# Will this change to a Trainium2 kernel pass its check?

The kernel runs 3 model parts in a row (vith, stable3, phimoe) on the 8 cores of one Trainium2 chip. It is written with Tile and Bass and kept as a source tree under src/, which a build step joins into one file. The check builds it, runs it in the instruction-level simulator with the race detector on, and compares the outputs with a reference. The source before the change passes.

## The change

~~~diff
--- a/src/common/consts.py
+++ b/src/common/consts.py
@@ -1,4 +1,4 @@
-from src.common.types import AX, BF, EPS, F32, NEG, OP
+from src.common.types import AX, BF, EPS, F32, I32, NEG, ONE, OP
 COLS = {"g_a": (0, 10), "b_a": (10, 10), "g_m": (20, 10), "b_m": (30, 10), "b_up": (40, 5), "g_s": (45, 20), "b_s": (65, 20), "g_p": (85, 16), "b_p": (101, 16)}
 TENSORS = {
     "eye": (0, (128, 128), BF, 0, 8),
@@ -24,7 +24,9 @@
     pool.affine_select(t.eye[:], t.zero[:], pattern=[[-1, 128]], compare_op=OP.not_equal, fill=1.0, base=0, channel_multiplier=1).then_inc(s.cst, 1)
     pool.affine_select(t.low[:], t.zero[:], pattern=[[-1, 128]], compare_op=OP.is_ge, fill=NEG, base=0, channel_multiplier=1)
     pool.affine_select(t.lowT[:], t.zero[:], pattern=[[1, 128]], compare_op=OP.is_ge, fill=NEG, base=0, channel_multiplier=-1)
-    pool.memset(t.qk[:], 1.0).then_inc(s.cst, 1)
+    for heads, pair in ((slice(0, 2), 0), (slice(2, 4), ONE)):
+        pool.memset(t.qk[:, :, heads, 80:82].bitcast(I32), pair)
+    pool.memset(t.qk[:, :, :, 82:].bitcast(I32), 0).then_inc(s.cst, 1)
     pool.affine_select(t.upper[:], t.zero[:], pattern=[[-1, 128]], compare_op=OP.is_ge, fill=1.0, base=0, channel_multiplier=1)
     pool.memset(t.one_all[:], 1.0).then_inc(s.cst, 1)
     dve.memset(t.eps[:, 0:1], EPS)
@@ -33,6 +35,7 @@
     dve.memset(t.sel[:], 0.0)
     dve.memset(t.rows4[:], 0.0)
     dve.memset(t.bcol[:], 0.0)
+    dve.memset(t.bcol_a[:], 0.0)
     dve.memset(t.v[:, :, :, 80:81], 1.0).then_inc(s.cst_d, 1)
 def make_sel(k):
     t, s, dve = k.t, k.s, k.dve
--- a/src/common/sections.py
+++ b/src/common/sections.py
@@ -1,6 +1,6 @@
 TILES = {
     "first": (
-        "eye low lowT one_row sel cols colf eps st mv rcp upper one_all zero b_qkv row_qkv hT xn w_raw w_qkv xs qk v "
+        "eye low lowT one_row sel cols colf eps st mv rcp upper one_all zero b_qkv row_qkv bcol_a hT xn w_raw w_qkv xs qk v "
         "qkT P w_o w_up w_down own b_o b_down xo got mix mT h2 h2T x1 all2 hid0 hid1 part0 part1 part2 inbox y0 n1 nT row3 "
         "bcol rows4 angles raw3 w3 tmp3 alln hn w_o3 gates gates_f chosen chosen_b count route pick pick_g back gates_all "
         "chosen_all w_gate0 w_gate1 w_gate1b w_upm cs sn P3a0 P3a1 P3b0 P3b1 part3 qkT3 qk3 v3 mix3 inbox3 mT3 rot turn "
--- a/src/common/sems.py
+++ b/src/common/sems.py
@@ -3,7 +3,7 @@
     "d_full", "d_free",
     "mark",
     "cst", "cst_d",
-    "colf", "wsc", "wsq",
+    "colf", "wsc", "wsv",
     "n_st", "n_ag", "n_sd", "n_rs", "n_xn",
     "rv",
     "cb_a", "cb_d",
--- a/src/common/types.py
+++ b/src/common/types.py
@@ -1,6 +1,7 @@
 from concourse import mybir
 BF, F32 = mybir.dt.bfloat16, mybir.dt.float32
 FN, OP, AX = mybir.ActivationFunctionType, mybir.AluOpType, mybir.AxisListType
+I32, ONE = mybir.dt.int32, 0x3F80
 EPS, SCALE, NEG = 1e-6, 0.111803399, -(2.0**100)
 ALL = [list(range(8))]
 
--- a/src/stable3/attend.py
+++ b/src/stable3/attend.py
@@ -36,5 +36,5 @@
     pe.wait_ge(s.d_free, max(d - 1, 0))
     pieces = [(sums[:, h, :], tile(weights_of(k, i, h // 2), h % 2, j), T.v3[:, j, h, :], j == 0, j == i) for h in range(HEADS) for j in range(i + 1)]
     multiply(k, pieces).then_inc(s.d_full, 1)
-    return weigh(k, d, 2 + i, sums, 4, T.mix3[:, i, :320].rearrange("p (h e) -> p h e", e=80))
+    return weigh(k, d, 4 + i, sums, 4, T.mix3[:, i, :320].rearrange("p (h e) -> p h e", e=80))
 
--- a/src/stable3/qkv.py
+++ b/src/stable3/qkv.py
@@ -1,10 +1,8 @@
-from concourse import mybir
 from src.common.exchange import GAIN
 from src.common.flip import blocks
 from src.common.stream import N
-from src.common.types import OP
+from src.common.types import I32, ONE, OP
 from src.stable3.config import HEADS, KT
-I32, ONE = mybir.dt.int32, 0x3F80
 def order_tokens(k, g):
     s, T = k.s, k.t
     k.pool.wait_ge((s.r_n1, s.r_n2)[g], GAIN)
--- a/src/vith/attend.py
+++ b/src/vith/attend.py
@@ -1,30 +1,36 @@
 from src.common.flip import blocks
 from src.common.softmax import exp_scores, lift, neg_max, weigh
 from src.common.types import AX
-def row_max(k, h, i, d, after_a):
+def queries(n):
+    return n // 2, n % 2, slice(n % 2 * 384, n % 2 * 384 + 384)
+def row_max(k, n, i, d, after_a):
     T, ps = k.t, k.pd[d % 2]
+    h, u, _ = queries(n)
+    i += 3 * u
     k.pe.wait_ge(k.s.a_free, after_a)
-    pieces = [(ps[:, u, :384], T.qkT[:80, h, i * 128 : i * 128 + 128], T.qkT[:80, 2 + h, u * 384 : u * 384 + 384], True, True) for u in range(2)]
+    pieces = [(ps[:, x, :384], T.qkT[:, h, i * 128 : i * 128 + 128], T.qkT[:, 2 + h, x * 384 : x * 384 + 384], True, True) for x in range(2)]
     return neg_max(k, d, pieces, ps[:, :, :384], T.qk[:, i, h, 80:81], AX.XY)
-def lift_half(k, h, u, d, after):
+def lift_part(k, n, d, after):
     T, out = k.t, blocks(k.pd[d % 2], 3, 128)
+    h, u, cols = queries(n)
     rows = [T.qk[:, 3 * u + i, h, :] for i in range(3)]
-    return lift(k, d, after, out, rows, out[:81].rearrange("p i n -> p (i n)"), T.qkT[:81, h, u * 384 : u * 384 + 384])
-def weights(k, h, j, a, after):
+    return lift(k, d, max(after, d - 1), out, rows, out.rearrange("p i n -> p (i n)"), T.qkT[:, h, cols])
+def weights(k, n, j, a, after):
     T, ps = k.t, k.pa[a % 2]
+    h, _, cols = queries(n)
     k.pe.wait_ge(k.s.d_free, after)
-    pieces = [(ps[:, u, :384], T.qkT[:81, 2 + h, j * 128 : j * 128 + 128], T.qkT[:81, h, u * 384 : u * 384 + 384], True, True) for u in range(2)]
-    return exp_scores(k, a, pieces, [(T.P[:, h, j].rearrange("p (u n) -> p u n", u=2), ps[:, :, :384])])
-def values(k, h, js, d, after_a):
+    pieces = [(ps[:, x, :384], T.qkT[:, 2 + h, j * 256 + x * 128 : j * 256 + x * 128 + 128], T.qkT[:, h, cols], True, True) for x in range(2)]
+    return exp_scores(k, a, pieces, [(T.P[:, h, 2 * j : 2 * j + 2, cols], ps[:, :, :384])])
+def values(k, n, d, after_a):
     s, T, pe = k.s, k.t, k.pe
-    sums = k.pd[d % 2][:, 0, :486].rearrange("p (i e) -> p i e", e=81)
+    h, u, _ = queries(n)
+    sums = k.pd[d % 2][:, 0, :243].rearrange("p (i e) -> p i e", e=81)
     pe.wait_ge(s.a_free, after_a)
     pe.wait_ge(s.d_free, max(d - 1, 0))
-    for j in js:
-        for i in range(6):
-            op = pe.matmul(sums[:, i, :], T.P[:, h, j, i * 128 : i * 128 + 128], T.v[:, j, h, :], start=j == 0 and i == 0, stop=j == 5, skip_group_check=True)
-    if js[-1] < 5:
-        return d
+    for j in range(6):
+        for i in range(3):
+            lo = (3 * u + i) * 128
+            op = pe.matmul(sums[:, i, :], T.P[:, h, j, lo : lo + 128], T.v[:, j, h, :], start=j == 0 and i == 0, stop=j == 5, skip_group_check=True)
     op.then_inc(s.d_full, 1)
-    return weigh(k, d, h, sums, 6, T.mix[:, :, h * 80 : h * 80 + 80])
+    return weigh(k, d, n, sums, 3, T.mix[:, 3 * u : 3 * u + 3, h * 80 : h * 80 + 80])
 
--- a/src/vith/load.py
+++ b/src/vith/load.py
@@ -12,18 +12,22 @@
         load(k, f"x{i}", t.xs[:, i], I["vith_x"][i * 128 : i * 128 + 128, :])
     def w(n):
         load(k, f"w_{n}", t.w_raw[:, "qkv".index(n)], I[f"vith_w_{n}"].rearrange("(p j) n -> p j n", p=128))
+    def b(n):
+        row(k, f"b_{n}", t.b_qkv[:, "qkv".index(n)], I[f"vith_b_{n}"])
     x(0)
     x(1)
     column(k, "g_a", I["vith_g_a"])
     column(k, "b_a", I["vith_b_a"])
-    for n in "kv":
-        w(n)
-    for n in "kv":
-        row(k, f"b_{n}", t.b_qkv[:, "qkv".index(n)], I[f"vith_b_{n}"])
-    for i in range(2, 6):
-        x(i)
-    row(k, "b_q", t.b_qkv[:, 0], I["vith_b_q"])
     w("q")
+    w("k")
+    b("q")
+    b("k")
+    x(2)
+    x(3)
+    w("v")
+    b("v")
+    x(4)
+    x(5)
 def second(k):
     t, I = k.t, k.ins
     k.pid = k.sp.partition_id()
--- a/src/vith/order.py
+++ b/src/vith/order.py
@@ -17,83 +17,70 @@
     stable3_load.early(k)
     load.third(k)
     consts.make(k)
-    warm.start(k, 80)
+    warm.start(k, 70)
+    warm.table(k, FN.Exp)
     consts.make_sel(k)
     for t in range(2):
         embed.stats(k, t)
-    for t in range(2):
-        embed.center(k, t, 0)
+    embed.center(k, 0, 0)
+    prep.bias_columns(k)
     prep.to_float(k, 0, 20, N["b_a"], 1)
-    prep.scale_weights(k, k.dve, "kv", range(6), k.s.wsc)
-    prep.scale_weights(k, k.act, "kv", range(6, 10), k.s.wsc)
+    prep.scale_weights(k, k.dve, "qk", range(6), k.s.wsc)
+    prep.scale_weights(k, k.act, "qk", range(6, 10), k.s.wsc)
     exchange.hello(k)
+    embed.center(k, 1, 0)
+    embed.stats(k, 2)
     a = d = 0
-    flipped, held = [], []
+    flipped, rows = [], []
     for t in range(TILES):
         a = embed.flip_tile(k, t, a)
         flipped.append(a)
-        if 0 < t < 5:
+        if t == 0:
+            a = bias = prep.bias_row(k, "qk", a)
+        if t + 3 < TILES:
+            embed.stats(k, t + 3)
+        if 0 < t < TILES - 1:
             embed.center(k, t + 1, flipped[t - 1])
-        if t == 4:
-            prep.scale_weights(k, k.dve, "q", range(10), k.s.wsq)
-        if t in (0, 4):
-            part = "q" if t else "kv"
-            d = prep.bias_row(k, part, d)
-            prep.bias_row_out(k, part, d - 1)
+        if t >= 2:
+            a = qkv.columns(k, t - 2, a, rows[t - 2])
         if t >= 1:
-            a = qkv.project(k, "kv", t - 1, a, flipped[t - 1])
-            held.append(a)
-        if t + 2 < 6:
-            embed.stats(k, t + 2)
-        if t >= 2:
-            a = qkv.columns(k, "kv", t - 2, a, held[t - 2])
+            a = qkv.project(k, "qk", t - 1, a, max(bias, flipped[t - 1]))
+            rows.append(a)
+        if t == 1:
+            prep.scale_weights(k, k.act, "v", range(10), k.s.wsv)
+        if t == 2:
+            a = prep.bias_row(k, "v", a)
+        if t >= 3:
+            a = qkv.project(k, "v", t - 3, a, a)
     out_proj.add_bias(k)
-    a = qkv.project(k, "kv", 5, a, flipped[5])
-    held.append(a)
-    a = qkv.columns(k, "kv", 4, a, held[4])
-    a = qkv.project(k, "q", 0, a, 0)
-    a = qkv.columns(k, "kv", 5, a, held[5])
+    a = qkv.columns(k, 4, a, rows[4])
+    a = qkv.project(k, "qk", 5, a, flipped[5])
+    a = qkv.project(k, "v", 3, a, 0)
+    a = qkv.columns(k, 5, a, a - 1)
     return a, d
-MAXIMA = {1: [(0, 0)], 2: [(0, 1)], 3: [(0, 2), (1, 0)], 4: [(0, 3), (1, 1)], 5: [(0, 4)]}
 def attention(k, a, d):
-    cols = []
-    for t in range(TILES):
-        rows = a if t else a - 1
-        if t < 5:
-            a = qkv.project(k, "q", t + 1, a, 0)
-        a = qkv.columns(k, "q", t, a, rows)
-        cols.append(a)
-        for h, i in MAXIMA.get(t, []):
-            d = attend.row_max(k, h, i, d, cols[t - 1])
-        if t == 4:
-            d = attend.lift_half(k, 0, 0, d, d - 1)
-    warm.table(k, FN.Exp)
-    d = attend.row_max(k, 0, 5, d, a)
-    d = attend.row_max(k, 1, 2, d, a)
-    first = d = attend.lift_half(k, 0, 1, d, d - 1)
-    d = attend.row_max(k, 1, 3, d, a)
-    prep.to_float(k, 20, 45, N["b_down"], 2)
-    weights.bias_columns(k)
-    prep.to_float(k, 45, 117, N["b_p"], 3)
-    for j in range(3):
-        a = attend.weights(k, 0, j, a, first)
-        if j < 2:
-            d = attend.row_max(k, 1, 4 + j, d, a - 1)
-    d = attend.lift_half(k, 1, 0, d, d - 1)
-    a = attend.weights(k, 0, 3, a, first)
-    second = d = attend.lift_half(k, 1, 1, d, d - 1)
-    for j in range(4, 6):
-        a = attend.weights(k, 0, j, a, first)
-    held = a
-    for j in range(6):
-        a = attend.weights(k, 1, j, a, second)
-        if j < 3:
-            d = attend.values(k, 0, (2 * j, 2 * j + 1), d, held)
-        elif j == 3:
-            d = attend.values(k, 1, (0, 1, 2), d, a - 1)
-        else:
-            d = attend.values(k, 1, (j - 1,), d, a - 1)
-    d = attend.values(k, 1, (5,), d, a)
+    cols, sums, held = a, None, None
+    for i in range(3):
+        d = attend.row_max(k, 0, i, d, cols)
+        if i < 2:
+            a = qkv.project(k, "v", 4 + i, a, 0)
+    for n in range(4):
+        scored = d
+        if n < 3:
+            d = attend.row_max(k, n + 1, 0, d, cols)
+        d = lifted = attend.lift_part(k, n, d, scored)
+        if n:
+            d = attend.values(k, n - 1, d, held)
+        for j in range(3):
+            a = attend.weights(k, n, j, a, lifted)
+            if n < 3 and j < 2:
+                d = attend.row_max(k, n + 1, j + 1, d, cols)
+        held = a
+        if n == 2:
+            prep.to_float(k, 20, 45, N["b_down"], 2)
+            weights.bias_columns(k)
+            prep.to_float(k, 45, 117, N["b_p"], 3)
+    d = attend.values(k, 3, d, held)
     return a, d
 def owner(k, a, d):
     out_proj.send_mix(k, d)
--- a/src/vith/out_proj.py
+++ b/src/vith/out_proj.py
@@ -8,7 +8,6 @@
     for n in ("b_o", *(f"own{i}" for i in range(6))):
         pool.wait_ge(s.ld[N[n] % 16], 16 * (N[n] // 16 + 1))
     pool.wait_ge(s.n_xn, 6)
-    pool.wait_ge(s.wsq, 1)
     pool.tensor_tensor(T.xo[:], T.own[:], T.b_o[:], OP.add).then_inc(s.xo, 1)
 def send_mix(k, after_d):
     k.pool.wait_ge(k.s.hello, GAIN)
--- a/src/vith/plan.py
+++ b/src/vith/plan.py
@@ -1,7 +1,8 @@
 from src.common.types import BF, F32
 TENSORS = {
     "b_qkv": (2848, (1, 3, 160), BF, 0, 0),
-    "row_qkv": (3808, (1, 3, 160), BF, 0, 0),
+    "row_qkv": (3808, (128, 3, 160), BF, 0, 0),
+    "bcol_a": (4768, (128, 10, 32), BF, 0, 0),
     "hT": (16384, (128, 10, 768), BF, 0, 0),
     "xn": (31744, (128, 2, 1280), BF, 0, 0),
     "w_raw": (44544, (128, 3, 10, 160), BF, 0, 0),
@@ -35,7 +36,7 @@
     "n1": (186496, (96, 1280), BF, 3, 5),
     "nT": (189056, (128, 2, 10, 32), BF, 3, 6),
 }
-FIRST = ["x0", "x1", "g_a", "b_a", "w_k", "w_v", "b_k", "b_v", "x2", "x3", "x4", "x5", "b_q", "w_q"]
+FIRST = ["x0", "x1", "g_a", "b_a", "w_q", "w_k", "b_q", "b_k", "x2", "x3", "w_v", "b_v", "x4", "x5"]
 SECOND = [f"own{t}" for t in range(6)] + ["g_m", "b_m", "b_up", "b_o", "b_down"]
 W_O = ["w_o0", "w_o1"]
 THIRD = ["w_up", "w_down"]
--- a/src/vith/prep.py
+++ b/src/vith/prep.py
@@ -1,7 +1,7 @@
 from src.common.consts import COLS, col
 from src.common.stream import N
 from src.common.types import FN, OP
-PARTS = {"q": slice(0, 1), "kv": slice(1, 3)}
+PARTS = {"qk": slice(0, 2), "v": slice(2, 3)}
 def to_float(k, lo, hi, last, count):
     for i in range(max(last - 15, 0), last + 1):
         k.dve.wait_ge(k.s.ld[i % 16], 16 * (i // 16 + 1))
@@ -17,21 +17,22 @@
         else:
             op = eng.tensor_scalar(out, raw, col(k, "g_a", j), None, OP.mult)
     op.then_inc(sem, 1)
-def bias_row(k, part, d):
-    s, t, pe = k.s, k.t, k.pe
-    out = k.pd[d % 2][:1, 0, : 160 * len(part)]
-    for n in ("b_a", *(f"w_{n}" for n in part)):
-        pe.wait_ge(s.ld[N[n] % 16], 16 * (N[n] // 16 + 1))
-    pe.wait_ge(s.d_free, max(d - 1, 0))
+def bias_columns(k):
+    lo = COLS["b_a"][0]
+    k.dve.tensor_copy(k.t.bcol_a[:, :, 0], k.t.cols[:, lo : lo + 10])
+def bias_row(k, part, a):
+    s, t, pe, act, slot = k.s, k.t, k.pe, k.act, k.pa[a % 2]
+    n = 160 * len(part)
+    for x in (*(f"w_{x}" for x in part), *(f"b_{x}" for x in part)):
+        pe.wait_ge(s.ld[N[x] % 16], 16 * (N[x] // 16 + 1))
+    pe.wait_ge(s.colf, 1)
+    pe.wait_ge(s.a_free, max(a - 1, 0))
     for j in range(10):
-        op = pe.matmul(out, t.cols[:, COLS["b_a"][0] + j : COLS["b_a"][0] + j + 1], t.w_raw[:, PARTS[part], j], start=j == 0, stop=j == 9)
-    op.then_inc(s.d_full, 1)
-    return d + 1
-def bias_row_out(k, part, d):
-    s, dve = k.s, k.dve
-    for n in part:
-        dve.wait_ge(s.ld[N[f"b_{n}"] % 16], 16 * (N[f"b_{n}"] // 16 + 1))
-    dve.wait_ge(s.d_full, d + 1)
-    out, b = (x[:, PARTS[part]].rearrange("p s n -> p (s n)") for x in (k.t.row_qkv, k.t.b_qkv))
-    dve.tensor_tensor(out, k.pd[d % 2][:1, 0, : 160 * len(part)], b, OP.add).then_inc(s.d_free, 1)
+        rows = slice(32 * (j % 4), 32 * (j % 4) + 32)
+        pe.matmul(slot[rows, 0, :n], t.bcol_a[:, j, :], t.w_raw[:, PARTS[part], j], start=j < 4, stop=j > 5 and j != 8)
+    b = t.b_qkv[:, PARTS[part]].rearrange("p s n -> p (s n)")
+    pe.matmul(slot[:32, 0, :n], t.eye[:1, :32], b, start=False, stop=True).then_inc(s.a_full, 1)
+    act.wait_ge(s.a_full, a + 1)
+    act.copy(t.row_qkv[:, PARTS[part]].rearrange("p s n -> p (s n)"), slot[:, 0, :n]).then_inc(s.a_free, 1)
+    return a + 1
 
--- a/src/vith/qkv.py
+++ b/src/vith/qkv.py
@@ -5,29 +5,23 @@
     s, T, pe, act = k.s, k.t, k.pe, k.act
     out = k.pa[a % 2][:, 0, : 160 * len(part)]
     pe.wait_ge(s.a_free, max(a - 1, after_a))
-    pe.wait_ge(s.wsc if part == "kv" else s.wsq, 2 if part == "kv" else 1)
+    pe.wait_ge(s.wsc if part == "qk" else s.wsv, 2 if part == "qk" else 1)
     for j in range(KT):
         pe.matmul(out, T.hT[:, j, t * 128 : t * 128 + 128], T.w_qkv[:, PARTS[part], j], start=j == 0, stop=False)
-    pe.wait_ge(s.d_free, 1 if part == "kv" else 2)
-    pe.matmul(out, T.one_row[:], T.row_qkv[:, PARTS[part]].rearrange("p s n -> p (s n)"), start=False, stop=True).then_inc(s.a_full, 1)
+    pe.matmul(out, T.rows4[:], T.row_qkv[:, PARTS[part]].rearrange("p s n -> p (s n)"), start=False, stop=True).then_inc(s.a_full, 1)
     act.wait_ge(s.cst, 3)
     act.wait_ge(s.a_full, a + 1)
     heads = out.rearrange("p (h e) -> p h e", e=80)
-    if part == "kv":
-        act.copy(T.qk[:, t, 2:, :80], heads[:, :2])
-        act.copy(T.v[:, t, :, :80], heads[:, 2:]).then_inc(s.a_free, 1)
-    else:
-        act.copy(T.qk[:, t, :2, :80], heads).then_inc(s.a_free, 1)
+    act.copy(T.qk[:, t, :, :80] if part == "qk" else T.v[:, t, :, :80], heads).then_inc(s.a_free, 1)
     return a + 1
-def columns(k, part, t, a, after_a):
+def columns(k, t, a, after_a):
     s, T = k.s, k.t
-    h0 = 2 if part == "kv" else 0
-    out = blocks(k.pa[a % 2], 2, 128)
+    out = blocks(k.pa[a % 2], 4, 128)
     k.pe.wait_ge(s.a_free, max(a - 1, after_a))
-    for i in range(2):
-        op = k.pe.transpose(out[:, i, :], T.qk[:, t, h0 + i, :], T.eye[:])
+    for i in range(4):
+        op = k.pe.transpose(out[:, i, :], T.qk[:, t, i, :], T.eye[:])
     op.then_inc(s.a_full, 1)
     k.act.wait_ge(s.a_full, a + 1)
-    k.act.copy(T.qkT[:81, h0 : h0 + 2, t * 128 : t * 128 + 128], out[:81]).then_inc(s.a_free, 1)
+    k.act.copy(T.qkT[:, :, t * 128 : t * 128 + 128], out).then_inc(s.a_free, 1)
     return a + 1
 
~~~

## Review

The change rewrites the vith order of projections, bias rows and attention. What does src/vith/order.py hold before the change, and what runs before the changed blocks?

~~~text
$ cat -n src/vith/order.py | sed -n '1,80p'
1	from src.common import consts, exchange, warm
2	from src.common.stream import N
3	from src.common.types import FN
4	from src.phimoe import load as phimoe_load
5	from src.phimoe import route
6	from src.stable3 import load as stable3_load
7	from src.stable3 import qkv as qkv3
8	from src.stable3 import weights
9	from src.vith import attend, embed, finish, load, mlp, norm2, out_proj, prep, qkv
10	from src.vith.config import GROUPS, HID, TILES
11	def front(k):
12	    load.first(k)
13	    load.second(k)
14	    stable3_load.small(k)
15	    phimoe_load.early(k)
16	    load.output(k)
17	    stable3_load.early(k)
18	    load.third(k)
19	    consts.make(k)
20	    warm.start(k, 80)
21	    consts.make_sel(k)
22	    for t in range(2):
23	        embed.stats(k, t)
24	    for t in range(2):
25	        embed.center(k, t, 0)
26	    prep.to_float(k, 0, 20, N["b_a"], 1)
27	    prep.scale_weights(k, k.dve, "kv", range(6), k.s.wsc)
28	    prep.scale_weights(k, k.act, "kv", range(6, 10), k.s.wsc)
29	    exchange.hello(k)
30	    a = d = 0
31	    flipped, held = [], []
32	    for t in range(TILES):
33	        a = embed.flip_tile(k, t, a)
34	        flipped.append(a)
35	        if 0 < t < 5:
36	            embed.center(k, t + 1, flipped[t - 1])
37	        if t == 4:
38	            prep.scale_weights(k, k.dve, "q", range(10), k.s.wsq)
39	        if t in (0, 4):
40	            part = "q" if t else "kv"
41	            d = prep.bias_row(k, part, d)
42	            prep.bias_row_out(k, part, d - 1)
43	        if t >= 1:
44	            a = qkv.project(k, "kv", t - 1, a, flipped[t - 1])
45	            held.append(a)
46	        if t + 2 < 6:
47	            embed.stats(k, t + 2)
48	        if t >= 2:
49	            a = qkv.columns(k, "kv", t - 2, a, held[t - 2])
50	    out_proj.add_bias(k)
51	    a = qkv.project(k, "kv", 5, a, flipped[5])
52	    held.append(a)
53	    a = qkv.columns(k, "kv", 4, a, held[4])
54	    a = qkv.project(k, "q", 0, a, 0)
55	    a = qkv.columns(k, "kv", 5, a, held[5])
56	    return a, d
57	MAXIMA = {1: [(0, 0)], 2: [(0, 1)], 3: [(0, 2), (1, 0)], 4: [(0, 3), (1, 1)], 5: [(0, 4)]}
58	def attention(k, a, d):
59	    cols = []
60	    for t in range(TILES):
61	        rows = a if t else a - 1
62	        if t < 5:
63	            a = qkv.project(k, "q", t + 1, a, 0)
64	        a = qkv.columns(k, "q", t, a, rows)
65	        cols.append(a)
66	        for h, i in MAXIMA.get(t, []):
67	            d = attend.row_max(k, h, i, d, cols[t - 1])
68	        if t == 4:
69	            d = attend.lift_half(k, 0, 0, d, d - 1)
70	    warm.table(k, FN.Exp)
71	    d = attend.row_max(k, 0, 5, d, a)
72	    d = attend.row_max(k, 1, 2, d, a)
73	    first = d = attend.lift_half(k, 0, 1, d, d - 1)
74	    d = attend.row_max(k, 1, 3, d, a)
75	    prep.to_float(k, 20, 45, N["b_down"], 2)
76	    weights.bias_columns(k)
77	    prep.to_float(k, 45, 117, N["b_p"], 3)
78	    for j in range(3):
79	        a = attend.weights(k, 0, j, a, first)
80	        if j < 2:
~~~

The lines showed front() and the start of the old attention(), with kv first and q later; front() calls embed, prep and qkv. What do the stat, center and flip steps wait for and write in src/vith/embed.py?

~~~text
$ cat -n src/vith/embed.py | sed -n '1,70p'
1	from src.common import norm
2	from src.common.flip import blocks, flip
3	from src.common.stream import N
4	ROWS = slice(0, 128)
5	def stats(k, t):
6	    n = N[f"x{t}"]
7	    k.dve.wait_ge(k.s.ld[n % 16], 16 * (n // 16 + 1))
8	    norm.root(k, t, ROWS, norm.part(k, t, k.t.xs[:, t], ROWS, 1280, range(4)))
9	def center(k, t, after_a):
10	    k.dve.wait_ge(k.s.a_full, after_a)
11	    norm.center(k, t, k.t.xs[:, t], ROWS, k.t.xn[:, t % 2])
12	def flip_tile(k, t, a):
13	    s, pe, act = k.s, k.pe, k.act
14	    pe.wait_ge(s.n_xn, t + 1)
15	    pe.wait_ge(s.a_free, max(a - 1, 0))
16	    slot = k.pa[a % 2]
17	    for u in range(2):
18	        op = flip(k, blocks(slot[:, u : u + 1], 5, 128), k.t.xn[:, t % 2], ROWS, range(5 * u, 5 * u + 5), 10)
19	    op.then_inc(s.a_full, 1)
20	    act.wait_ge(s.a_full, a + 1)
21	    for u in range(2):
22	        op = act.copy(k.t.hT[:, 5 * u : 5 * u + 5, t * 128 : t * 128 + 128], blocks(slot[:, u : u + 1], 5, 128))
23	    op.then_inc(s.a_free, 1)
24	    return a + 1
~~~

The first lines showed front() calling consts.make and consts.make_sel after the loads. Which engine writes zero, eye, qk, rows4 and the other constants in src/common/consts.py, and where do cst and cst_d increase?

~~~text
$ cat -n src/common/consts.py | sed -n '1,70p'
1	from src.common.types import AX, BF, EPS, F32, NEG, OP
2	COLS = {"g_a": (0, 10), "b_a": (10, 10), "g_m": (20, 10), "b_m": (30, 10), "b_up": (40, 5), "g_s": (45, 20), "b_s": (65, 20), "g_p": (85, 16), "b_p": (101, 16)}
3	TENSORS = {
4	    "eye": (0, (128, 128), BF, 0, 8),
5	    "low": (256, (128, 128), BF, 0, 8),
6	    "lowT": (512, (128, 128), BF, 0, 8),
7	    "one_row": (768, (1, 128), BF, 0, 8),
8	    "rows4": (13760, (128, 128), BF, 0, 8),
9	    "sel": (1024, (128, 2, 32), BF, 0, 8),
10	    "cols": (1152, (128, 117), BF, 0, 8),
11	    "colf": (1408, (128, 117), F32, 0, 8),
12	    "eps": (1888, (128, 2), F32, 0, 8),
13	    "st": (1920, (128, 3, 4, 6), F32, 0, 8),
14	    "mv": (2208, (128, 3, 8), F32, 0, 8),
15	    "rcp": (2304, (128, 2, 8), F32, 0, 8),
16	    "upper": (7840, (128, 128), BF, 0, 8),
17	    "one_all": (8096, (128, 128), BF, 0, 8),
18	    "zero": (8384, (128, 128), F32, 0, 0),
19	}
20	def make(k):
21	    t, s, dve, pool = k.t, k.s, k.dve, k.pool
22	    pool.memset(t.zero[:], 0.0).then_inc(s.cst, 1)
23	    pool.wait_ge(s.cst, 1)
24	    pool.affine_select(t.eye[:], t.zero[:], pattern=[[-1, 128]], compare_op=OP.not_equal, fill=1.0, base=0, channel_multiplier=1).then_inc(s.cst, 1)
25	    pool.affine_select(t.low[:], t.zero[:], pattern=[[-1, 128]], compare_op=OP.is_ge, fill=NEG, base=0, channel_multiplier=1)
26	    pool.affine_select(t.lowT[:], t.zero[:], pattern=[[1, 128]], compare_op=OP.is_ge, fill=NEG, base=0, channel_multiplier=-1)
27	    pool.memset(t.qk[:], 1.0).then_inc(s.cst, 1)
28	    pool.affine_select(t.upper[:], t.zero[:], pattern=[[-1, 128]], compare_op=OP.is_ge, fill=1.0, base=0, channel_multiplier=1)
29	    pool.memset(t.one_all[:], 1.0).then_inc(s.cst, 1)
30	    dve.memset(t.eps[:, 0:1], EPS)
31	    dve.memset(t.eps[:, 1:2], -0.5)
32	    dve.memset(t.one_row[:], 1.0)
33	    dve.memset(t.sel[:], 0.0)
34	    dve.memset(t.rows4[:], 0.0)
35	    dve.memset(t.bcol[:], 0.0)
36	    dve.memset(t.v[:, :, :, 80:81], 1.0).then_inc(s.cst_d, 1)
37	def make_sel(k):
38	    t, s, dve = k.t, k.s, k.dve
39	    dve.wait_ge(s.cst, 2)
40	    dve.wait_ge(s.cst_d, 1)
41	    for c in range(4):
42	        dve.memset(t.rows4[32 * c : 32 * c + 1, :], 1.0)
43	    with k.nc.allow_low_precision("sums of 0 and 1"):
44	        for i in range(2):
45	            op = dve.tensor_reduce(t.sel[:, i, i * 16 : i * 16 + 16], t.eye[:].rearrange("p (r q) -> p q r", q=16), AX.X, OP.add)
46	    op.then_inc(s.cst_d, 1)
47	def col(k, name, j, rows=slice(0, 128)):
48	    return k.t.colf[rows, COLS[name][0] + j : COLS[name][0] + j + 1]
~~~

The first lines showed MAXIMA and lift_half calls in the old attention. What do neg_max, lift, exp_scores and weigh in src/common/softmax.py wait for, write and count?

~~~text
$ cat -n src/common/softmax.py | sed -n '1,80p'
1	from src.common.types import FN, OP, SCALE
2	def multiply(k, pieces):
3	    for out, lhsT, rhs, start, stop in pieces:
4	        op = k.pe.matmul(out, lhsT, rhs, start=start, stop=stop)
5	    return op
6	def neg_max(k, d, pieces, scores, out, axis):
7	    s = k.s
8	    k.pe.wait_ge(s.d_free, max(d - 1, 0))
9	    multiply(k, pieces).then_inc(s.d_full, 1)
10	    k.dve.wait_ge(s.d_full, d + 1)
11	    k.dve.tensor_reduce(out, scores, axis, OP.max, negate=True).then_inc(s.d_free, 1)
12	    return d + 1
13	def lift(k, d, after, blocks, sources, moved, out):
14	    s = k.s
15	    k.pe.wait_ge(s.d_free, after)
16	    for i, src in enumerate(sources):
17	        op = k.pe.transpose(blocks[:, i, :], src, k.t.eye[:])
18	    op.then_inc(s.d_full, 1)
19	    k.dve.wait_ge(s.d_full, d + 1)
20	    k.dve.tensor_copy(out, moved).then_inc(s.d_free, 1)
21	    return d + 1
22	def exp_scores(k, a, pieces, moves):
23	    s = k.s
24	    k.pe.wait_ge(s.a_free, max(a - 1, 0))
25	    multiply(k, pieces).then_inc(s.a_full, 1)
26	    k.act.wait_ge(s.a_full, a + 1)
27	    for out, scores in moves:
28	        op = k.act.activation(out, scores, FN.Exp, scale=SCALE)
29	    op.then_inc(s.a_free, 1)
30	    return a + 1
31	def weigh(k, d, n, sums, count, out):
32	    s, dve = k.s, k.dve
33	    r = k.t.rcp[:, n % 2, :count]
34	    dve.wait_ge(s.d_full, d + 1)
35	    dve.reciprocal(r, sums[:, :, 80]).then_inc(s.rv, 1)
36	    dve.wait_ge(s.rv, n + 1)
37	    dve.tensor_tensor(out, sums[:, :, :80], r.unsqueeze(2).to_broadcast([128, count, 80]), OP.mult).then_inc(s.d_free, 1)
38	    return d + 1
~~~

The first lines showed prep.scale_weights and prep.bias_row in the front order. What do these functions in src/vith/prep.py wait for before the change?

~~~text
$ cat -n src/vith/prep.py | sed -n '1,40p'
1	from src.common.consts import COLS, col
2	from src.common.stream import N
3	from src.common.types import FN, OP
4	PARTS = {"q": slice(0, 1), "kv": slice(1, 3)}
5	def to_float(k, lo, hi, last, count):
6	    for i in range(max(last - 15, 0), last + 1):
7	        k.dve.wait_ge(k.s.ld[i % 16], 16 * (i // 16 + 1))
8	    k.dve.tensor_copy(k.t.colf[:, lo:hi], k.t.cols[:, lo:hi]).then_inc(k.s.colf, 1)
9	def scale_weights(k, eng, part, js, sem):
10	    for n in part:
11	        eng.wait_ge(k.s.ld[N[f"w_{n}"] % 16], 16 * (N[f"w_{n}"] // 16 + 1))
12	    eng.wait_ge(k.s.colf, 1)
13	    for j in js:
14	        out, raw = (x[:, PARTS[part], j] for x in (k.t.w_qkv, k.t.w_raw))
15	        if eng is k.act:
16	            op = eng.activation(out, raw, FN.Copy, scale=col(k, "g_a", j))
17	        else:
18	            op = eng.tensor_scalar(out, raw, col(k, "g_a", j), None, OP.mult)
19	    op.then_inc(sem, 1)
20	def bias_row(k, part, d):
21	    s, t, pe = k.s, k.t, k.pe
22	    out = k.pd[d % 2][:1, 0, : 160 * len(part)]
23	    for n in ("b_a", *(f"w_{n}" for n in part)):
24	        pe.wait_ge(s.ld[N[n] % 16], 16 * (N[n] // 16 + 1))
25	    pe.wait_ge(s.d_free, max(d - 1, 0))
26	    for j in range(10):
27	        op = pe.matmul(out, t.cols[:, COLS["b_a"][0] + j : COLS["b_a"][0] + j + 1], t.w_raw[:, PARTS[part], j], start=j == 0, stop=j == 9)
28	    op.then_inc(s.d_full, 1)
29	    return d + 1
30	def bias_row_out(k, part, d):
31	    s, dve = k.s, k.dve
32	    for n in part:
33	        dve.wait_ge(s.ld[N[f"b_{n}"] % 16], 16 * (N[f"b_{n}"] // 16 + 1))
34	    dve.wait_ge(s.d_full, d + 1)
35	    out, b = (x[:, PARTS[part]].rearrange("p s n -> p (s n)") for x in (k.t.row_qkv, k.t.b_qkv))
36	    dve.tensor_tensor(out, k.pd[d % 2][:1, 0, : 160 * len(part)], b, OP.add).then_inc(s.d_free, 1)
~~~

bias_columns in the change reads cols before to_float waits for loads, and row_qkv would end at 3808+960=4768 where bcol_a starts. Candidate hazards: unwaited read of b_a columns; neighbours of 3808 to 5408; rv counts. How do the vith loads fill cols?

~~~text
$ cat -n src/vith/load.py | sed -n '1,60p'
1	import concourse.bass as bass
2	from src.common.consts import COLS
3	from src.common.stream import load
4	def column(k, name, src):
5	    lo, n = COLS[name]
6	    load(k, name, k.t.cols[:, lo : lo + n], src.rearrange("(p j) -> p j", p=128))
7	def row(k, name, dst, src):
8	    load(k, name, dst, src.rearrange("(a n) -> a n", a=1))
9	def first(k):
10	    t, I = k.t, k.ins
11	    def x(i):
12	        load(k, f"x{i}", t.xs[:, i], I["vith_x"][i * 128 : i * 128 + 128, :])
13	    def w(n):
14	        load(k, f"w_{n}", t.w_raw[:, "qkv".index(n)], I[f"vith_w_{n}"].rearrange("(p j) n -> p j n", p=128))
15	    x(0)
16	    x(1)
17	    column(k, "g_a", I["vith_g_a"])
18	    column(k, "b_a", I["vith_b_a"])
19	    for n in "kv":
20	        w(n)
21	    for n in "kv":
22	        row(k, f"b_{n}", t.b_qkv[:, "qkv".index(n)], I[f"vith_b_{n}"])
23	    for i in range(2, 6):
24	        x(i)
25	    row(k, "b_q", t.b_qkv[:, 0], I["vith_b_q"])
26	    w("q")
27	def second(k):
28	    t, I = k.t, k.ins
29	    k.pid = k.sp.partition_id()
30	    for x in range(6):
31	        load(k, f"own{x}", t.own[x * 16 : x * 16 + 16, :], I["vith_x"][bass.ds(k.pid * 16 + 128 * x, 16), :])
32	    column(k, "g_m", I["vith_g_m"])
33	    column(k, "b_m", I["vith_b_m"])
34	    column(k, "b_up", I["vith_b_up"])
35	    for n in ("b_o", "b_down"):
36	        load(k, n, getattr(t, n)[:], I[f"vith_{n}"][:].partition_broadcast(96))
37	def output(k):
38	    w = k.ins["vith_w_o"].rearrange("(p j) n -> p j n", p=128)
39	    for i in range(2):
40	        load(k, f"w_o{i}", k.t.w_o[:, i * 5 : i * 5 + 5], w[:, i * 5 : i * 5 + 5])
41	def third(k):
42	    load(k, "w_up", k.t.w_up[:], k.ins["vith_w_up"].rearrange("(p j) n -> p j n", p=128))
43	    load(k, "w_down", k.t.w_down[:], k.ins["vith_w_down"].rearrange("(p j) n -> p j n", p=128))
~~~

Prep lines 6 to 7 showed that to_float waits for loads up to its last name, by the number in N. How does src/common/stream.py number the loads and what else orders them with DVE?

~~~text
$ cat -n src/common/stream.py | sed -n '1,50p'
1	from src.phimoe import plan as phimoe
2	from src.stable3 import plan as stable3
3	from src.vith import plan as vith
4	ORDER = vith.FIRST + vith.SECOND + stable3.SMALL + phimoe.EARLY + vith.W_O + stable3.EARLY + vith.THIRD
5	ORDER += phimoe.FIRST + phimoe.MIDDLE + stable3.LATE + phimoe.MIDDLE_B + phimoe.LATE_B + phimoe.LATE_A
6	N = {name: n for n, name in enumerate(ORDER)}
7	def load(k, name, dst, src, window=16, **how):
8	    n = N[name]
9	    if n >= window:
10	        k.sp.wait_ge(k.s.ld[(n - window) % 16], 16 * ((n - window) // 16 + 1))
11	    k.sp.dma_start(out=dst, in_=src, **how).then_inc(k.s.ld[n % 16], 16)
~~~

Embed lines 5 to 11 showed that stats waits for x loads and center for a_full, both handing work to norm. Does src/common/norm.py place any wait on DVE that covers the b_a load?

~~~text
$ cat -n src/common/norm.py | sed -n '1,60p'
1	from src.common.types import EPS, OP
2	def part(k, n, x, rows, width, quarters):
3	    w = width // 4
4	    for i in quarters:
5	        op = k.dve.bn_stats(k.t.st[rows, n % 3, i, :], x[:, i * w : (i + 1) * w])
6	    return op
7	def root(k, n, rows, last):
8	    s, dve = k.s, k.dve
9	    st, mv = k.t.st[rows, n % 3], k.t.mv[rows, n % 3]
10	    last.then_inc(s.n_st, 1)
11	    dve.wait_ge(s.n_st, n + 1)
12	    dve.bn_aggr(mv[:, 0:2], st[:]).then_inc(s.n_ag, 1)
13	    k.pool.wait_ge(s.n_ag, n + 1)
14	    mv = k.t.mv[:, n % 3]
15	    k.pool.tensor_tensor(mv[:, 3:4], mv[:, 1:2], k.t.eps[:, 0:1], OP.add).then_inc(s.n_sd, 1)
16	    k.pool.wait_ge(s.n_sd, n + 1)
17	    k.pool.tensor_tensor(mv[:, 2:3], mv[:, 3:4], k.t.eps[:, 1:2], OP.pow).then_inc(s.n_rs, 1)
18	def center(k, n, x, rows, out):
19	    mv = k.t.mv[rows, n % 3]
20	    k.dve.wait_ge(k.s.n_rs, n + 1)
21	    k.dve.tensor_scalar(out, x, mv[:, 0:1], mv[:, 2:3], OP.subtract, OP.mult).then_inc(k.s.n_xn, 1)
~~~

The diff has row_qkv at 3808 and bcol_a at 4768; the stable3 and phimoe neighbours are not shown yet. Which tiles in src/ start at a byte address from 2000 to 15999, and in which sections do they live?

~~~text
$ grep -rnE '^ *"[A-Za-z0-9_]+": \(([0-9]{4}|1[0-9]{4}), ' src
src/stable3/plan.py:3:    "row3": (9856, (128, 2, 480), BF, 2, 7),
src/stable3/plan.py:4:    "bcol": (11776, (128, 20, 32), BF, 0, 2),
src/stable3/plan.py:5:    "cs": (15616, (128, 4, 20), BF, 0, 7),
src/stable3/plan.py:6:    "sn": (15776, (128, 4, 20), BF, 0, 7),
src/stable3/plan.py:7:    "angles": (15936, (128, 2, 4, 10), BF, 0, 7),
src/stable3/plan.py:13:    "w_o3": (16384, (128, 3, 2560), BF, 5, 7),
src/stable3/plan.py:24:    "mix3": (4768, (128, 4, 384), BF, 4, 7),
src/stable3/plan.py:28:    "turn": (2848, (128, 2, 8, 20), F32, 5, 7),
src/common/consts.py:8:    "rows4": (13760, (128, 128), BF, 0, 8),
src/common/consts.py:9:    "sel": (1024, (128, 2, 32), BF, 0, 8),
src/common/consts.py:10:    "cols": (1152, (128, 117), BF, 0, 8),
src/common/consts.py:11:    "colf": (1408, (128, 117), F32, 0, 8),
src/common/consts.py:12:    "eps": (1888, (128, 2), F32, 0, 8),
src/common/consts.py:13:    "st": (1920, (128, 3, 4, 6), F32, 0, 8),
src/common/consts.py:14:    "mv": (2208, (128, 3, 8), F32, 0, 8),
src/common/consts.py:15:    "rcp": (2304, (128, 2, 8), F32, 0, 8),
src/common/consts.py:16:    "upper": (7840, (128, 128), BF, 0, 8),
src/common/consts.py:17:    "one_all": (8096, (128, 128), BF, 0, 8),
src/common/consts.py:18:    "zero": (8384, (128, 128), F32, 0, 0),
src/vith/plan.py:3:    "b_qkv": (2848, (1, 3, 160), BF, 0, 0),
src/vith/plan.py:4:    "row_qkv": (3808, (1, 3, 160), BF, 0, 0),
src/vith/plan.py:5:    "hT": (16384, (128, 10, 768), BF, 0, 0),
src/vith/plan.py:13:    "P": (16384, (128, 2, 6, 768), BF, 1, 1),
src/vith/plan.py:27:    "all2": (16384, (128, 3, 8, 10, 2, 16), BF, 2, 4),
src/phimoe/plan.py:5:    "gates": (8352, (128, 2, 2), BF, 0, 8),
src/phimoe/plan.py:6:    "gates_all": (8896, (128, 2, 16), BF, 0, 8),
src/phimoe/plan.py:7:    "chosen_all": (8960, (128, 2, 16), BF, 4, 8),
src/phimoe/plan.py:8:    "gates_f": (11808, (128, 4), F32, 4, 8),
src/phimoe/plan.py:9:    "chosen": (11840, (128, 4), F32, 4, 8),
src/phimoe/plan.py:10:    "chosen_b": (11872, (128, 4), BF, 4, 8),
src/phimoe/plan.py:11:    "count": (11904, (128, 1), mybir.dt.int32, 4, 8),
src/phimoe/plan.py:12:    "route": (11936, (128, 72), F32, 4, 8),
src/phimoe/plan.py:13:    "pick": (12224, (128, 2, 128), BF, 4, 8),
src/phimoe/plan.py:14:    "pick_g": (12736, (128, 2, 128), BF, 4, 8),
src/phimoe/plan.py:15:    "back": (13248, (128, 256), BF, 4, 8),
src/phimoe/plan.py:24:    "hid_rows": (4768, (128, 512), BF, 8, 8),
~~~

Norm, stream and load gave DVE no wait for b_a: number 3 in FIRST (x0, x1, g_a, b_a), while stats wait on numbers 0 and 1. So bias_columns ahead of to_float is a suspected race. Order lines 8 and 76 showed a bias_columns in stable3's weights too. Does src/stable3/weights.py show the load wait that its bias_columns makes?

~~~text
$ cat -n src/stable3/weights.py | sed -n '1,45p'
1	from src.common.consts import COLS, col
2	from src.common.stream import N
3	from src.common.types import FN, OP
4	def combine(k, j):
5	    s, T, act, dve = k.s, k.t, k.act, k.dve
6	    if j == 0:
7	        act.wait_ge(s.colf, 3)
8	        for n in ("q0", "k0", "v0"):
9	            act.wait_ge(s.ld[N[n] % 16], 16 * (N[n] // 16 + 1))
10	        for n in ("q1", "k1", "v1"):
11	            dve.wait_ge(s.ld[N[n] % 16], 16 * (N[n] // 16 + 1))
12	    act.wait_ge(s.cb_d, max(j - 1, 0))
13	    tmp = T.tmp3[:, j % 2].rearrange("p (s c) -> p s c", s=3)
14	    act.activation(tmp, T.raw3[:, :, 0, j, :], FN.Copy, scale=col(k, "g_s", j)).then_inc(s.cb_a, 1)
15	    dve.wait_ge(s.cb_a, j + 1)
16	    dve.scalar_tensor_tensor(T.w3[:, j], T.raw3[:, :, 1, j, :], col(k, "g_s", 10 + j), tmp, OP.mult, OP.add).then_inc(s.cb_d, 1)
17	def bias_columns(k):
18	    n = N["b_s"]
19	    k.dve.wait_ge(k.s.ld[n % 16], 16 * (n // 16 + 1))
20	    lo = COLS["b_s"][0]
21	    k.dve.tensor_copy(k.t.bcol[:, :, 0], k.t.cols[:, lo : lo + 20])
22	def bias(k, a):
23	    s, T, pe, act, slot = k.s, k.t, k.pe, k.act, k.pa[a % 2]
24	    pe.wait_ge(s.colf, 3)
25	    for n in ("q0", "q1", "k0", "k1", "v0", "v1"):
26	        pe.wait_ge(s.ld[N[n] % 16], 16 * (N[n] // 16 + 1))
27	    pe.wait_ge(s.a_free, max(a - 1, 0))
28	    for b in range(2):
29	        for n in range(20):
30	            rows = slice(32 * (n % 4), 32 * (n % 4) + 32)
31	            op = pe.matmul(slot[rows, b, :480], T.bcol[:, n, :], T.raw3[:, :, n // 10, n % 10, b * 160 : b * 160 + 160], start=n < 4, stop=n >= 16)
32	    op.then_inc(s.a_full, 1)
33	    act.wait_ge(s.a_full, a + 1)
34	    act.copy(T.row3[:], slot[:, :, :480]).then_inc(s.a_free, 1)
35	    return a + 1
~~~

Order line 20 showed warm.start ahead of the stats. Which engines does src/common/warm.py use, and do its steps put a wait on DVE or write a slot that the bias rows use?

~~~text
$ cat -n src/common/warm.py | sed -n '1,20p'
1	def start(k, count):
2	    k.pe.wait_ge(k.s.cst, 2)
3	    k.pe.wait_ge(k.s.cst_d, 1)
4	    for _ in range(count):
5	        k.pe.matmul(k.pd[1][:, 0, :128], k.t.eye[:], k.t.eye[:], start=True, stop=True)
6	def keep_d(k, d, data, count):
7	    k.pe.wait_ge(k.s.d_free, max(d - 1, 0))
8	    for _ in range(count):
9	        k.pe.matmul(k.pd[d % 2][:, 0, :], k.t.eye[:], data, start=True, stop=True)
10	def table(k, fn):
11	    k.act.activation(k.t.mv[:, 0, 7:8], k.t.eps[:, 0:1], fn)
~~~

Stable3 weights line 19 waits for b_s ahead of its copy, whereas the changed prep.bias_columns has no such wait. warm.table (line 11) reads eps on ACT, and the change moves it early. Which ACT waits in src/common and elsewhere stand ahead of it, so that eps is ordered after its memset?

~~~text
$ grep -rnE 'warm\.|act\.wait_ge|\.eps|\.table\(|hello\(' src
src/stable3/order.py:38:        warm.table(k, FN.Exp)
src/stable3/order.py:59:        k.act.wait_ge(k.s.t_p0, 2 * SENT)
src/stable3/finish.py:11:    act.wait_ge(s.a_full, a + 1)
src/stable3/weights.py:7:        act.wait_ge(s.colf, 3)
src/stable3/weights.py:9:            act.wait_ge(s.ld[N[n] % 16], 16 * (N[n] // 16 + 1))
src/stable3/weights.py:12:    act.wait_ge(s.cb_d, max(j - 1, 0))
src/stable3/weights.py:33:    act.wait_ge(s.a_full, a + 1)
src/stable3/out_proj.py:12:    k.act.wait_ge(s.a_full, a + 1)
src/stable3/qkv.py:44:    act.wait_ge(s.cst_d, 3)
src/stable3/qkv.py:45:    act.wait_ge(s.a_full, n + 1)
src/stable3/qkv.py:50:        act.wait_ge(s.rp, 2 * max(t - 1, 0))
src/stable3/qkv.py:75:    k.act.wait_ge(s.a_full, a + 1)
src/common/norm.py:15:    k.pool.tensor_tensor(mv[:, 3:4], mv[:, 1:2], k.t.eps[:, 0:1], OP.add).then_inc(s.n_sd, 1)
src/common/norm.py:17:    k.pool.tensor_tensor(mv[:, 2:3], mv[:, 3:4], k.t.eps[:, 1:2], OP.pow).then_inc(s.n_rs, 1)
src/common/warm.py:11:    k.act.activation(k.t.mv[:, 0, 7:8], k.t.eps[:, 0:1], fn)
src/common/consts.py:30:    dve.memset(t.eps[:, 0:1], EPS)
src/common/consts.py:31:    dve.memset(t.eps[:, 1:2], -0.5)
src/common/exchange.py:5:def hello(k):
src/common/softmax.py:26:    k.act.wait_ge(s.a_full, a + 1)
src/vith/norm2.py:28:    k.act.wait_ge(s.colf, 2)
src/vith/norm2.py:29:    k.act.wait_ge(s.a_full, a + 1)
src/vith/mlp.py:21:    k.act.wait_ge(s.a_full, a + 1)
src/vith/order.py:20:    warm.start(k, 80)
src/vith/order.py:29:    exchange.hello(k)
src/vith/order.py:70:    warm.table(k, FN.Exp)
src/vith/order.py:115:    warm.keep_d(k, d, k.t.raw3[:, 0, 0].rearrange("p j c -> p (j c)")[:, :512], 14)
src/vith/order.py:116:    warm.table(k, FN.Gelu_apprx_tanh)
src/vith/out_proj.py:26:    k.act.wait_ge(s.a_full, a + 1)
src/vith/embed.py:20:    act.wait_ge(s.a_full, a + 1)
src/vith/qkv.py:13:    act.wait_ge(s.cst, 3)
src/vith/qkv.py:14:    act.wait_ge(s.a_full, a + 1)
src/vith/qkv.py:30:    k.act.wait_ge(s.a_full, a + 1)
src/phimoe/experts.py:84:    act.wait_ge(s.a_full, a + 1)
src/phimoe/order.py:13:    warm.keep_d(k, d, some(k), 3)
src/phimoe/order.py:20:    warm.keep_d(k, d, some(k), 14)
~~~

The source lines show two unordered accesses, cols on DVE and eps on ACT. Which failure does the check report for the changed kernel?

## Verdict

1. The change moves q and k first, puts bias rows on the a counter, adds bcol_a and reorders attention.
2. Heaviest: the new prep.bias_columns copies cols[:, 10:20] on DVE. vith/load.py line 18 fills them by DMA b_a, number 3 in FIRST, semaphore ld[3]. Formerly the PE bias_row waited for b_a (prep.py lines 23 to 24). Now DVE has waited for x0 and x1 (embed.py line 7), cst, cst_d, n_st and n_rs; the Pool chain in norm.py lines 13 to 17 waits for no load. to_float, which waits for b_a, comes after the copy. stable3/weights.py line 19 has such a wait. Should fire: DMA write against DVE read.
3. warm.table now reads eps on ACT ahead of the first ACT wait in front(), while consts.py line 30 writes eps on DVE. Unordered too; a bad read is possible if ACT is earlier, but the race is likelier.
4. Memory: bcol_a is 4768 to 5408; mix3 at 4768 begins in phase 4, hid_rows in phase 8. Closed.
5. rv: softmax.py line 36 waits for n+1; four vith weighs, then 4+i in stable3. Closed.

Forecast: data race.

## The check

~~~text
tile_stack_vith_stable3_phimoe.py: 45 modules, 1686 lines
E   concourse.bass_interp.WorkerRaceCondition: Worker process crashed during simulation: 1 (exit code 1), 2 (exit code 1), 3 (exit code 1), 4 (exit code 1), 5 (exit code 1), 6 (exit code 1), 7 (exit code 1), 8 (exit code 1)
E   Worker 1 raised bass_rust.RaceCondition: Single-core race (core 0)
E   READ(timed_kernel/eps_102) without proper synchronization with prior op WRITE(timed_kernel/eps_102) which is DVE instruction #1, but this READ is only synchronized with DVE instructions through #0.
E   Prior Instruction I-295 : DVE Memset out=[dt.float32@timed_kernel/eps_102_set:[[2, 128], [1, 1]]] mode=Const constant=897988541  layer=timed_kernel
E   Current Instruction I-375 : ACT Activation out=[dt.float32@timed_kernel/mv_104_set+7:[[24, 128], [1, 1]]] in=[dt.float32@timed_kernel/eps_102_set:[[2, 128], [1, 1]], 0, 1, 0] func=ActivationFunctionType.Exp  layer=timed_kernel
E   Prior WRITE AP: PhysicalAccessPattern(ap=[[2, 128], [1, 1]], offset=0, dtype=dt.float32, dynamic_ap_info=None, memref='timed_kernel/eps_102', memsetref='timed_kernel/eps_102_set', shape_register=None, bass_ap=None)
E   Current READ AP: PhysicalAccessPattern(ap=[[2, 128], [1, 1]], offset=0, dtype=dt.float32, dynamic_ap_info=None, memref='timed_kernel/eps_102', memsetref='timed_kernel/eps_102_set', shape_register=None, bass_ap=None)
E   Shadow view of prior WRITE:5
E   Shadow view of current READ:5
E   Prior Instruction Traceback:
E     File "test_sim_stack_vith_stable3_phimoe.py", line 1161, in test_tile_stack_vith_stable3_phimoe
E       _rtest()
E     File "test_sim_stack_vith_stable3_phimoe.py", line 867, in test_tile_stack_vith_stable3_phimoe
E       _ret = tile_stack_vith_stable3_phimoe_kernel(tc, ins, outs)
E     File "src/main.py:13, in tile_stack_vith_stable3_phimoe_kernel
E       schedule__run(common_kernel__open_kernel(tc, ins, outs))
E     File "src/schedule.py:25, in schedule__run
E       a, d = vith_order__front(k)
E     File "src/vith/order.py:19, in vith_order__front
E       common_consts__make(k)
E     File "src/common/consts.py:32, in common_consts__make
E       dve.memset(t.eps[:, 0:1], common_types__EPS)
E   Current Instruction Traceback:
E     File "test_sim_stack_vith_stable3_phimoe.py", line 1161, in test_tile_stack_vith_stable3_phimoe
E       _rtest()
E     File "test_sim_stack_vith_stable3_phimoe.py", line 867, in test_tile_stack_vith_stable3_phimoe
E       _ret = tile_stack_vith_stable3_phimoe_kernel(tc, ins, outs)
E     File "src/main.py:13, in tile_stack_vith_stable3_phimoe_kernel
E       schedule__run(common_kernel__open_kernel(tc, ins, outs))
E     File "src/schedule.py:25, in schedule__run
E       a, d = vith_order__front(k)
E     File "src/vith/order.py:21, in vith_order__front
E       common_warm__table(k, common_types__FN.Exp)
E     File "src/common/warm.py:11, in common_warm__table
E       k.act.activation(k.t.mv[:, 0, 7:8], k.t.eps[:, 0:1], fn)
E   caused by RuntimeError: in instruction I-375: OpDebugInfo(OpDebugInfoData { op_name: None, tensorizer_id: None, filename: Some("tile_stack_vith_stable3_phimoe.py"), lineno: Some(582), bass_funcname: Some("common_warm__table"), kernel_name: Some("test_tile_stack_vith_stable3_phimoe:timed_kernel"), 
E   (The other workers' errors are in this exception's `raised`, and on stderr.)
1 failed
~~~

## Finding the cause

The result answered which failure is reported: RaceCondition on eps, the DVE memset of consts.py against the ACT read of warm.table. It did not name the cols read. Does an ACT wait for cst_d, with a DVE wait for b_a, let the kernel pass?

The message names a READ of eps by ACT Activation I-375 (src/common/warm.py line 11, called from src/vith/order.py line 21) against the WRITE by DVE Memset I-295 (src/common/consts.py, dve.memset of eps[:, 0:1]). The change added warm.table right after warm.start, and warm.start makes only PE wait for cst and cst_d. Before the change the table load stood in attention(), behind ACT's colf and a_full waits. ACT now has no wait ahead of it. The last DVE memset of consts.make increments cst_d, so a wait for 1 orders the read. The source shows a second race of the same kind, not yet reported: prep.bias_columns reads the b_a columns on DVE with no wait for ld[3], whose wait comes only in the following to_float. The patch orders both reads.

~~~diff
--- a/src/vith/order.py
+++ b/src/vith/order.py
@@ -18,6 +18,7 @@
     load.third(k)
     consts.make(k)
     warm.start(k, 70)
+    k.act.wait_ge(k.s.cst_d, 1)
     warm.table(k, FN.Exp)
     consts.make_sel(k)
     for t in range(2):
--- a/src/vith/prep.py
+++ b/src/vith/prep.py
@@ -18,6 +18,8 @@
             op = eng.tensor_scalar(out, raw, col(k, "g_a", j), None, OP.mult)
     op.then_inc(sem, 1)
 def bias_columns(k):
+    n = N["b_a"]
+    k.dve.wait_ge(k.s.ld[n % 16], 16 * (n // 16 + 1))
     lo = COLS["b_a"][0]
     k.dve.tensor_copy(k.t.bcol_a[:, :, 0], k.t.cols[:, lo : lo + 10])
 def bias_row(k, part, a):
~~~

The eps race should go away, since ACT then follows the DVE memsets, and the cols read follows its DMA. The kernel likely passes. The open risk is the start and stop flags of the 32-row groups in bias_row, whose simulator rule was not read.

~~~text
tile_stack_vith_stable3_phimoe.py: 45 modules, 1689 lines
Relative error of output 0 in the simulator: 3.503e-03
Relative error of output 1 in the simulator: 5.013e-03
Relative error of output 2 in the simulator: 6.032e-03
1 passed
~~~

The fix was run again with one part left out at a time (lines of the changed kernel):
- src/vith/order.py:21: needed; without it: E   concourse.bass_interp.WorkerRaceCondition: Worker process crashed during simulation: 1 (exit code 1), 2 (exit code 1), 3 (exit code 1), 4 (exit code 1), 5 (exit code 1), 6 (exit code 1), 7 (exit c
- src/vith/prep.py:21: needed; without it: E   concourse.bass_interp.WorkerRaceCondition: Worker process crashed during simulation: 1 (exit code 1), 2 (exit code 1), 3 (exit code 1), 4 (exit code 1), 5 (exit code 1), 6 (exit code 1), 7 (exit c

## Why

The change calls warm.table in front(), where ACT reads eps with no wait ahead of it, while DVE writes eps in consts.make; warm.start makes PE wait for cst_d, not ACT. The run reported a RaceCondition on this pair. The new prep.bias_columns also copies the b_a columns of cols on DVE before to_float waits for their load. The passing version adds an ACT wait for cst_d and a DVE wait for b_a's ld semaphore. With either one left out the run raised WorkerRaceCondition; both printed lines are cut before a tile, so the race on cols rests on the source. The ACT read of eps raced with no ACT wait ahead of it, and held, before the change and in the passing version, behind an ACT wait for a semaphore that DVE raises after the write.

Read before the verdict: src/vith/order.py:1-80, src/vith/embed.py:1-70, src/common/consts.py:1-70, src/common/softmax.py:1-80, src/vith/prep.py:1-40, src/vith/load.py:1-60, src/common/stream.py:1-50, src/common/norm.py:1-60, src/stable3/weights.py:1-45, src/common/warm.py:1-20.
